# Will this change to a Trainium2 kernel pass its check?

The kernel runs 3 model parts in a row (electra, cnx2, lstm) on the 8 cores of one Trainium2 chip. It is written with Tile and Bass and kept as a source tree under src/, which a build step joins into one file. The check builds it, runs it in the instruction-level simulator with the race detector on, and compares the outputs with a reference. The source before the change passes.

## The change

~~~diff
--- a/src/electra/loads.py
+++ b/src/electra/loads.py
@@ -16,15 +16,15 @@
     out = [Load("e_vec", a["e_vec"][:, i, :], ins[f"electra_{n}"].partition_broadcast(KEEP)) for i, n in enumerate(("b_o", "g_a", "b_a", "b_down", "g_m", "b_m"))]
     return out + [Load("e_brow", a["e_brow"][0:1, :], ins["electra_b_up"].unsqueeze(0))]
 def second(env):
-    a, ins, pid = env.arena, env.ins, env.pid["sp"]
-    x, res = ins["electra_x"], a["e_res"]
-    out = [Load("e_wo", a["e_wo"][:], ins["electra_w_o"].rearrange("(h e) d -> e h d", e=64)),
-           Load("e_res", res[0:WIN - HALO, :], x[bass.ds(pid * B_ROWS + 253, WIN - HALO), :]),
-           Load("e_res", res[WIN - HALO:WIN, :], x[bass.ds((pid * B_ROWS + 304) % 640, HALO), :]),
-           Load("e_res", res[WIN:KEEP, :], x[bass.ds(pid * A_ROWS, A_ROWS), :])]
+    a, ins = env.arena, env.ins
     up = ins["electra_w_up"].rearrange("(k p) c -> p k c", p=128)
-    out += [Load("e_wup", a["e_wup"][:, :, 1024 * h:1024 * h + 1024], up[:, :, 1024 * h:1024 * h + 1024]) for h in range(2)]
-    return out
+    return [Load("e_wo", a["e_wo"][:], ins["electra_w_o"].rearrange("(h e) d -> e h d", e=64)),
+            *[Load("e_wup", a["e_wup"][:, :, 1024 * h:1024 * h + 1024], up[:, :, 1024 * h:1024 * h + 1024]) for h in range(2)]]
+def residual(env):
+    x, res, pid = env.ins["electra_x"], env.arena["e_res"], env.pid["sp"]
+    return [Load("e_res", res[0:WIN - HALO, :], x[bass.ds(pid * B_ROWS + 253, WIN - HALO), :]),
+            Load("e_res", res[WIN - HALO:WIN, :], x[bass.ds((pid * B_ROWS + 304) % 640, HALO), :]),
+            Load("e_res", res[WIN:KEEP, :], x[bass.ds(pid * A_ROWS, A_ROWS), :])]
 def third(env):
     a, down = env.arena, env.ins["electra_w_down"].rearrange("(k p) c -> p k c", p=128)
     return [Load("e_wdown", a["e_wdown"][:, 8 * h:8 * h + 8, :], down[:, 8 * h:8 * h + 8, :]) for h in range(2)]
--- a/src/electra/qkv.py
+++ b/src/electra/qkv.py
@@ -8,9 +8,6 @@
     nc, a, ident = env.nc, env.arena, env.arena["ident"]
     pe, act, dve, hold = s.pe, s.act, s.dve, env.stream.hold
     copied, made = [], []
-    hold(nc.vector, "e_bqk", "e_bv")
-    b = dve(nc.vector.tensor_copy(out=a["e_bqk32"][:], in_=a["e_bqk"][:]))
-    s.note("e_bv32", (dve, dve(nc.vector.tensor_copy(out=a["e_bv32"][:], in_=a["e_bv"][:]))))
     def turn(t):
         hold(nc.tensor, "e_x", first=1 if t < 2 else None)
         ps = s.take((t % 2, 0)).bitcast(BF16)
@@ -47,7 +44,9 @@
         if t + 1 < TILES:
             turn(t + 1)
         qkv(t)
-    dve.hold(nc.vector, b)
+    hold(nc.vector, "e_bqk", "e_bv")
+    s.note("e_bv32", (dve, dve(nc.vector.tensor_copy(out=a["e_bv32"][:], in_=a["e_bv"][:]))))
+    dve.hold(nc.vector, dve(nc.vector.tensor_copy(out=a["e_bqk32"][:], in_=a["e_bqk"][:])))
     keep(slice(0, 512), 0, made[3])
     m = keep(slice(512, 640), 1, made[4])
     s.note("e_qk", (dve, m), (act, act.n))
--- a/src/schedule.py
+++ b/src/schedule.py
@@ -22,10 +22,11 @@
     issue(s, small, queue=env.nc.scalar)
     constants.build(env, s, 3072)
     exchange.hello(env, s)
+    issue(s, eloads.second(env))
     env.read_core_index()
     env.stream.issue_pool(s, eloads.rows(env), columns.loads(env, "e_stage", eloads.vectors(env)), cloads.small(env, 0), cloads.small(env, 1), lloads.state(env))
     wide, thin = lloads.w_in(env), lloads.w_back(env)
-    issue(s, eloads.second(env) + mixed(wide[0:5], thin[0:10]))
+    issue(s, eloads.residual(env) + mixed(wide[0:5], thin[0:10]))
     qkv.run(env, s)
     attend.run(env, s)
     rows.between(env, s, lloads.w_back(env, "pool")[10:28])
~~~

## Review

The diff moves the e_wo and e_wup loads before read_core_index, splits off residual, and moves two bias copies in qkv.py. Which source files hold the stream, the arena and the schedule?

~~~text
$ wc -l src/*
    1 src/NAME
  206 src/build.py
   10 src/cnx2/config.py
   69 src/cnx2/conv.py
   76 src/cnx2/ffn.py
   47 src/cnx2/finish.py
   46 src/cnx2/layer.py
   10 src/cnx2/loads.py
   17 src/cnx2/plan.py
   26 src/cnx2/prepare.py
   35 src/cnx2/response.py
   27 src/common/arena.py
   22 src/common/columns.py
   30 src/common/constants.py
   17 src/common/env.py
   20 src/common/exchange.py
   16 src/common/fold.py
    5 src/common/heat.py
   45 src/common/lines.py
   16 src/common/map.py
   25 src/common/norm.py
   33 src/common/stream.py
    6 src/common/tables.py
   10 src/common/views.py
   93 src/electra/attend.py
    8 src/electra/config.py
   72 src/electra/ffn.py
   40 src/electra/leave.py
   30 src/electra/loads.py
   24 src/electra/plan.py
   60 src/electra/qkv.py
   51 src/electra/rows.py
    9 src/lstm/config.py
   63 src/lstm/layer.py
   30 src/lstm/loads.py
   22 src/lstm/plan.py
  166 src/lstm/post.py
   35 src/lstm/prepare.py
   68 src/lstm/recur.py
   34 src/lstm/rows.py
   13 src/main.py
   54 src/schedule.py
 1687 total
~~~

The listing showed 42 files, with src/schedule.py at 54 lines and src/common/stream.py at 33. src/schedule.py: in what order are loads issued, on which queues, and what stands before read_core_index?

~~~text
$ cat -n src/schedule.py | sed -n '1,54p'
1	from src.cnx2 import layer as cnx2
2	from src.cnx2 import loads as cloads
3	from src.cnx2 import prepare as cprep
4	from src.common import columns, constants, exchange
5	from src.common.lines import section
6	from src.common.map import place
7	from src.electra import attend, ffn, leave, qkv, rows
8	from src.electra import loads as eloads
9	from src.lstm import layer as lstm
10	from src.lstm import loads as lloads
11	from src.lstm import prepare
12	from src.lstm import rows as lrows
13	def mixed(wide, thin):
14	    n, out = -(-len(thin) // len(wide)), []
15	    for i, load in enumerate(wide):
16	        out += [load, *thin[n * i:n * i + n]]
17	    return out
18	def electra(env, s):
19	    issue = env.stream.issue
20	    x, small = eloads.first(env)
21	    issue(s, x)
22	    issue(s, small, queue=env.nc.scalar)
23	    constants.build(env, s, 3072)
24	    exchange.hello(env, s)
25	    env.read_core_index()
26	    env.stream.issue_pool(s, eloads.rows(env), columns.loads(env, "e_stage", eloads.vectors(env)), cloads.small(env, 0), cloads.small(env, 1), lloads.state(env))
27	    wide, thin = lloads.w_in(env), lloads.w_back(env)
28	    issue(s, eloads.second(env) + mixed(wide[0:5], thin[0:10]))
29	    qkv.run(env, s)
30	    attend.run(env, s)
31	    rows.between(env, s, lloads.w_back(env, "pool")[10:28])
32	    issue(s, eloads.third(env) + cloads.weights(env, 0) + mixed(cloads.weights(env, 1), thin[28:34]) + mixed(wide[5:], thin[34:]) + lloads.initial(env),
33	          gate=s.board["e_mixR"][0])
34	    marks = rows.mix_out(env, s)
35	    hid = ffn.up(env, s, marks)
36	    cprep.cols(env, s, 1, (2, 0))
37	    prepare.initial(env, s, (2, 1))
38	    cprep.diagonals(env, s, 0, 3, 7)
39	    leave.turn(env, s, ffn.down(env, s, hid))
40	    return lloads.mlp_small(env) + lloads.mlp(env)
41	def run(env):
42	    place(env.arena)
43	    constants.identity(env)
44	    with section(env, "main") as s:
45	        left = electra(env, s)
46	        cnx2.run(env, s, left)
47	        posts = lstm.run(env, s)
48	        banks = [b[:] for b in env.arena.banks]
49	        for line in (s.pe, s.act, s.dve):
50	            s.done(line, line.n, *banks)
51	    leave.store(env)
52	    lrows.store(env)
53	    for p in posts:
54	        p.store()
~~~

schedule.py showed the x loads, small loads on the scalar queue, constants.build, exchange.hello, read_core_index at line 25, then the pool loads and eloads.second at line 28. stream.py: how are counts and holds assigned per load?

~~~text
$ cat -n src/common/stream.py | sed -n '1,33p'
1	RING = 12
2	LOADED = 16
3	class Load:
4	    def __init__(self, name, dst, src):
5	        self.name, self.dst, self.src = name, dst, src
6	class Stream:
7	    def __init__(self, env):
8	        self.env, self.at, self.own, self.here = env, 0, 0, {}
9	        self.ring = [env.tc.alloc_semaphore(f"load{i}") for i in range(RING)]
10	    def issue(self, s, loads, queue=None, gate=None):
11	        eng = queue or self.env.nc.sync
12	        if gate and loads:
13	            gate[0].hold(eng, gate[1])
14	        for load in loads:
15	            slot, turn = self.at % RING, self.at // RING
16	            self.at += 1
17	            if turn:
18	                eng.wait_ge(self.ring[slot], LOADED * turn)
19	            self.start(s, eng, load, self.ring[slot], LOADED * (turn + 1))
20	    def issue_pool(self, s, *groups):
21	        for group in groups:
22	            self.own += 1
23	            sem = self.env.tc.alloc_semaphore(f"pload{self.own}")
24	            for load in group:
25	                self.start(s, self.env.nc.gpsimd, load, sem, LOADED * len(group))
26	    def start(self, s, eng, load, sem, count):
27	        eng.dma_start(out=load.dst, in_=load.src).then_inc(sem, LOADED)
28	        self.here.setdefault(load.name, {})[sem.num] = (sem, count)
29	        s.done_at.setdefault((sem, count), []).append(self.env.arena[load.name][:])
30	    def hold(self, engine, *names, first=None):
31	        for name in names:
32	            for sem, count in [*self.here[name].values()][:first]:
33	                engine.wait_ge(sem, count)
~~~

The diff rewrites part of the loads in src/electra/loads.py. That file before the change: which tiles do first, rows, second and third load, and with which keys?

~~~text
$ cat -n src/electra/loads.py | sed -n '1,30p'
1	from concourse import bass
2	from src.common.stream import Load
3	from src.electra.config import A_ROWS, B_ROWS, HALO, KEEP, WIN
4	def first(env):
5	    a, ins = env.arena, env.ins
6	    x = ins["electra_x"].rearrange("(t p) d -> p t d", p=128)
7	    kp = lambda n: ins[f"electra_w_{n}"].rearrange("(k p) c -> p k c", p=128)
8	    return [Load("e_x", a["e_x"][:, 0:2, :], x[:, 0:2, :]), Load("e_x", a["e_x"][:, 2:5, :], x[:, 2:5, :])], [
9	        Load("e_wqk", a["e_wqk"][:, :, 0:64], kp("q")), Load("e_wqk", a["e_wqk"][:, :, 64:128], kp("k")), Load("e_wv", a["e_wv"][:], kp("v")),
10	        *[Load("e_bqk", a["e_bqk"][64 * i:64 * i + 64, :], ins[f"electra_b_{n}"].unsqueeze(1)) for i, n in enumerate("qk")],
11	        Load("e_bv", a["e_bv"][:], ins["electra_b_v"].unsqueeze(1))]
12	def vectors(env):
13	    return [env.ins[f"electra_{n}"] for n in ("g_a", "b_a", "g_m", "b_m")]
14	def rows(env):
15	    a, ins = env.arena, env.ins
16	    out = [Load("e_vec", a["e_vec"][:, i, :], ins[f"electra_{n}"].partition_broadcast(KEEP)) for i, n in enumerate(("b_o", "g_a", "b_a", "b_down", "g_m", "b_m"))]
17	    return out + [Load("e_brow", a["e_brow"][0:1, :], ins["electra_b_up"].unsqueeze(0))]
18	def second(env):
19	    a, ins, pid = env.arena, env.ins, env.pid["sp"]
20	    x, res = ins["electra_x"], a["e_res"]
21	    out = [Load("e_wo", a["e_wo"][:], ins["electra_w_o"].rearrange("(h e) d -> e h d", e=64)),
22	           Load("e_res", res[0:WIN - HALO, :], x[bass.ds(pid * B_ROWS + 253, WIN - HALO), :]),
23	           Load("e_res", res[WIN - HALO:WIN, :], x[bass.ds((pid * B_ROWS + 304) % 640, HALO), :]),
24	           Load("e_res", res[WIN:KEEP, :], x[bass.ds(pid * A_ROWS, A_ROWS), :])]
25	    up = ins["electra_w_up"].rearrange("(k p) c -> p k c", p=128)
26	    out += [Load("e_wup", a["e_wup"][:, :, 1024 * h:1024 * h + 1024], up[:, :, 1024 * h:1024 * h + 1024]) for h in range(2)]
27	    return out
28	def third(env):
29	    a, down = env.arena, env.ins["electra_w_down"].rearrange("(k p) c -> p k c", p=128)
30	    return [Load("e_wdown", a["e_wdown"][:, 8 * h:8 * h + 8, :], down[:, 8 * h:8 * h + 8, :]) for h in range(2)]
~~~

The diff moves the e_bqk32 and e_bv32 copies in src/electra/qkv.py. That file before the change: where is e_bqk32 read, by which engines, and behind which hold?

~~~text
$ cat -n src/electra/qkv.py | sed -n '1,60p'
1	from concourse import mybir
2	from concourse.alu_op_type import AluOpType as Op
3	from src.common.arena import BF16
4	from src.common.heat import heat
5	from src.electra.config import TILES
6	Act = mybir.ActivationFunctionType
7	def run(env, s):
8	    nc, a, ident = env.nc, env.arena, env.arena["ident"]
9	    pe, act, dve, hold = s.pe, s.act, s.dve, env.stream.hold
10	    copied, made = [], []
11	    hold(nc.vector, "e_bqk", "e_bv")
12	    b = dve(nc.vector.tensor_copy(out=a["e_bqk32"][:], in_=a["e_bqk"][:]))
13	    s.note("e_bv32", (dve, dve(nc.vector.tensor_copy(out=a["e_bv32"][:], in_=a["e_bv"][:]))))
14	    def turn(t):
15	        hold(nc.tensor, "e_x", first=1 if t < 2 else None)
16	        ps = s.take((t % 2, 0)).bitcast(BF16)
17	        for k in range(4):
18	            mm = nc.tensor.transpose(ps[:, 128 * k:128 * k + 128], a["e_x"][:, t, 128 * k:128 * k + 128], ident[:])
19	        mark = pe(mm)
20	        out, src = a["e_xT"][:, :, 128 * t:128 * t + 128], ps[:, 0:512].rearrange("p (k c) -> p k c", k=4)
21	        if t % 2 == 0:
22	            pe.hold(nc.vector, mark)
23	            copied.append((dve, dve(nc.vector.tensor_copy(out=out, in_=src))))
24	        else:
25	            pe.hold(nc.scalar, mark)
26	            copied.append((act, act(nc.scalar.activation(out, src, Act.Copy))))
27	        s.give((t % 2, 0), *copied[t])
28	    def qkv(t):
29	        copied[t][0].hold(nc.tensor, copied[t][1])
30	        cols = slice(128 * t, 128 * t + 128)
31	        qk, v = a.banks[2][:, t // 4, 128 * (t % 4):128 * (t % 4) + 128], a.banks[3][:, 0, 64 * t:64 * t + 64]
32	        for k in range(4):
33	            nc.tensor.matmul(qk, lhsT=a["e_wqk"][:, k, :], rhs=a["e_xT"][:, k, cols], start=k == 0, stop=k == 3)
34	        for k in range(4):
35	            mm = nc.tensor.matmul(v, lhsT=a["e_xT"][:, k, cols], rhs=a["e_wv"][:, k, :], start=k == 0, stop=k == 3)
36	        made.append(pe(mm))
37	    def keep(cols, i, mark):
38	        width = cols.stop - cols.start
39	        pe.hold(nc.vector, mark)
40	        m = dve(nc.vector.tensor_scalar(out=a["e_qT"][:, cols], in0=a.banks[2][0:64, i, 0:width], scalar1=a["e_bqk32"][0:64, :], scalar2=0.125, op0=Op.add, op1=Op.mult))
41	        dve.hold(nc.scalar, m)
42	        s.give((2, i), act, act(nc.scalar.activation(a["e_kT"][:, cols], a.banks[2][64:128, i, 0:width], Act.Identity, bias=a["e_bqk32"][64:128, :])))
43	        return m
44	    turn(0)
45	    hold(nc.tensor, "e_wqk", "e_wv")
46	    for t in range(TILES):
47	        if t + 1 < TILES:
48	            turn(t + 1)
49	        qkv(t)
50	    dve.hold(nc.vector, b)
51	    keep(slice(0, 512), 0, made[3])
52	    m = keep(slice(512, 640), 1, made[4])
53	    s.note("e_qk", (dve, m), (act, act.n))
54	    m = dve(nc.vector.tensor_copy(out=a["e_v"][:], in_=a.banks[3][:, 0, 0:320].rearrange("p (t e) -> p t e", t=TILES)))
55	    s.give((3, 0), dve, m)
56	    s.note("e_v", (dve, m))
57	    heat(env, s.take((3, 1)), 4)
58	    s.done(pe, made[4], "e_x", "e_wqk", "e_xT", "e_wv")
59	    s.done(dve, dve.n, "e_xT", "e_bqk", "e_bqk32", "e_bv")
60	    s.done(act, act.n, "e_xT", "e_bqk32")
~~~

Those lines showed a ring of 12 semaphores whose reuse waits on the queue's engine, per-key counts in stream.here, holds waiting for the counts under a key (all of them, or the leading ones where first is given), e_bqk32 made by the vector engine and read in keep by vector and scalar. Hazards to check: memory shared by e_wo or e_wup early, ring count or queue blocking, scalar count on the ring, bias ordering, pid. map.py: how is memory placed?

~~~text
$ cat -n src/common/map.py | sed -n '1,16p'
1	from src.cnx2 import plan as cnx2
2	from src.common import constants
3	from src.electra import plan as electra
4	from src.lstm import plan as lstm
5	def place(a):
6	    small = a.stack(0, constants.PLAN + cnx2.CONSTS + cnx2.SHARED + lstm.CONSTS)
7	    weights = a.stack(small, electra.WEIGHTS)
8	    assert a.stack(small, lstm.MLP + lstm.POST_ROWS) <= weights
9	    kept = a.stack(weights, electra.KEPT + cnx2.MAIL + cnx2.KEPT)
10	    state = a.stack(kept, lstm.STATE)
11	    bridge = a.stack(state, electra.CONSTS + electra.BRIDGE)
12	    work = max(a.stack(bridge, electra.FRONT), a.stack(bridge, electra.BACK), a.stack(state, cnx2.WORK))
13	    cweights = a.stack(work, cnx2.WEIGHTS)
14	    assert a.stack(work, lstm.POST) <= cweights
15	    end = a.stack(cweights, lstm.RECUR)
16	    print("arena:", a.base, small, weights, kept, state, bridge, work, cweights, end)
~~~

The placement is to be read from the plan of each part. electra/plan.py: in which lists do e_wo, e_wup, e_res, e_bqk, e_bqk32, e_bv and e_bv32 lie?

~~~text
$ cat -n src/electra/plan.py | sed -n '1,24p'
1	from src.common.arena import BF16, F32
2	from src.electra.config import D, E, HEADS, KEEP
3	WEIGHTS = [
4	    ("e_wqk", (128, 4, 128), BF16), ("e_wv", (128, 4, 64), BF16), ("e_wo", (64, HEADS, D), BF16),
5	    ("e_wup", (128, 4, 2048), BF16), ("e_wdown", (128, 16, D), BF16),
6	    ("e_brow", (128, 2048), BF16),
7	]
8	CONSTS = [
9	    ("e_bqk", (128, 1), BF16), ("e_bqk32", (128, 1), F32), ("e_bv", (64, 1), BF16), ("e_bv32", (64, 1), F32),
10	    ("e_vec", (KEEP, 6, D), BF16),
11	    ("e_res", (KEEP, D), BF16), ("e_stage", (16, 128), BF16), ("col_a", (128, 16), F32),
12	]
13	BRIDGE = [
14	    ("e_mixT", (64, 648), BF16), ("e_mixR", (64, HEADS, KEEP), BF16), ("e_x1", (KEEP, D), F32), ("e_bias", (KEEP, D), F32), ("e_mv", (KEEP, 8), F32),
15	]
16	FRONT = [
17	    ("e_x", (128, 5, D), BF16), ("e_xT", (128, 4, 640), BF16), ("e_qT", (64, 640), BF16), ("e_kT", (64, 640), BF16),
18	    ("e_v", (128, 5, E), BF16), ("e_p", (128, 2, 640), BF16), ("e_pT", (128, 2, 5, 128), BF16), ("e_max", (128, 8), F32), ("e_sum", (128, 8), F32),
19	]
20	BACK = [
21	    ("e_t", (KEEP, D), F32), ("e_stats", (KEEP, 24), F32), ("e_nx", (KEEP, D), BF16),
22	    ("e_nT", (128, 4, KEEP), BF16), ("e_hid", (128, 16, KEEP), BF16),
23	]
24	KEPT = [("e_y0", (KEEP, D), BF16), ("e_y0all", (KEEP, HEADS, D), BF16)]
~~~

constants.build runs between the x loads and the moved weights. constants.py: which tiles does it write, and on which engine?

~~~text
$ cat -n src/common/constants.py | sed -n '1,30p'
1	from concourse import bass, masks
2	from src.common.arena import BF16, F32
3	from src.common.heat import heat
4	PLAN = [
5	    ("ident", (128, 128), BF16), ("ones", (128, 128), BF16), ("mean32", (128, 128), F32), ("part", (128, 32), BF16), ("heat", (128, 512), BF16),
6	    ("half", (128, 4), F32), ("eps5", (128, 1), F32), ("eps6", (128, 1), F32), ("edge", (128, 2), F32), ("edges", (128, 9), F32), ("warm", (1, 32), F32), ("hello", (1, 8), F32),
7	]
8	def identity(env):
9	    masks.make_identity(env.nc, env.arena["ident"][:])
10	def build(env, s, hid):
11	    nc, a = env.nc, env.arena
12	    values = (("ones", 1.0), ("heat", 0.0), ("part", 1 / 128), ("mean32", 1 / hid), ("eps5", 1e-5), ("eps6", 1e-6))
13	    for name, value in values:
14	        s.note(name, (s.dve, s.dve(nc.vector.memset(a[name][:], value))))
15	    s.dve(nc.vector.memset(a["half"][:, 0:2], -0.5))
16	    s.note("half", (s.dve, s.dve(nc.vector.memset(a["half"][:, 2:4], 0.5))))
17	    s.done(s.dve, s.dve.n, "half", "ones", "heat", "part", "mean32", "eps5", "eps6")
18	    s.need(nc.tensor, "ones", "heat")
19	    heat(env, s.take((0, 1)), 9)
20	    nc.gpsimd.memset(a["edges"][:], 1.0)
21	    z = s.pool(nc.gpsimd.memset(a["e_brow"][:], 0.0))
22	    s.pool.hold(nc.gpsimd, z)
23	    nc.gpsimd.memset(a["edges"][:, 0:1], 0.0)
24	    z = s.pool(nc.gpsimd.memset(a["edges"][:, 8:9], 0.0))
25	    s.pool.hold(nc.gpsimd, z)
26	    s.note("edges", (s.pool, z))
27	def edge_masks(env, s):
28	    m = s.pool(env.nc.gpsimd.tensor_copy(out=env.arena["edge"][:], in_=env.arena["edges"][:, bass.ds(env.pid["pool"], 2)]))
29	    s.note("edge", (s.pool, m))
30	    s.done(s.pool, m, "edge", "edges")
~~~

read_core_index sets env.pid, which residual reads. env.py: which engines read the index?

~~~text
$ cat -n src/common/env.py | sed -n '1,17p'
1	from src.common.arena import Arena
2	from src.common.lines import Line
3	from src.common.stream import Stream
4	class Env:
5	    def __init__(self, tc, ins, outs):
6	        self.tc, self.nc, self.outs = tc, tc.nc, outs
7	        self.ins = {k: v[:] if hasattr(v, "name") else v for k, v in ins.items()}
8	        self.arena = Arena(tc.nc)
9	        self.lines = [Line(tc, n) for n in ("pe", "act", "dve", "pool")]
10	        self.transfers = []
11	        self.stream = Stream(self)
12	        self.warmed = 0
13	        self.pid = {}
14	    def read_core_index(self):
15	        self.pid = {"sp": self.nc.sync.partition_id(), "pool": self.nc.gpsimd.partition_id()}
16	    def eps(self, value, rows):
17	        return self.arena[{1e-5: "eps5", 1e-6: "eps6"}[value]][0:rows, :]
~~~

map.py and plan.py put e_wo and e_wup in WEIGHTS above the small constants, with lstm.MLP and POST_ROWS stacked over the same start, and e_res in CONSTS under cnx2.WORK. The users of the moved tiles over src/: which lines read or write them, and behind which holds?

~~~text
$ grep -rnE 'e_wo\b|e_wup|e_res|e_bv32|e_bqk|e_bv\b' src
src/electra/rows.py:14:    env.stream.hold(nc.gpsimd, "e_res", "e_vec")
src/electra/rows.py:15:    s.note("e_x1", (pool, pool(nc.gpsimd.tensor_tensor(out=x1[:], in0=a["e_res"][:], in1=vec[:, 0, :], op=Op.add))))
src/electra/rows.py:17:    s.done(pool, pool.n, "e_res", "e_bias")
src/electra/rows.py:38:    env.stream.hold(nc.tensor, "e_wo")
src/electra/rows.py:43:            mm = nc.tensor.matmul(ps, lhsT=a["e_mixR"][:, h, :], rhs=a["e_wo"][:, h, HALF * half:HALF * half + HALF], start=h == 0, stop=h == HEADS - 1)
src/electra/rows.py:45:    s.done(pe, pe.n, "e_mixR", "e_wo")
src/electra/plan.py:4:    ("e_wqk", (128, 4, 128), BF16), ("e_wv", (128, 4, 64), BF16), ("e_wo", (64, HEADS, D), BF16),
src/electra/plan.py:5:    ("e_wup", (128, 4, 2048), BF16), ("e_wdown", (128, 16, D), BF16),
src/electra/plan.py:9:    ("e_bqk", (128, 1), BF16), ("e_bqk32", (128, 1), F32), ("e_bv", (64, 1), BF16), ("e_bv32", (64, 1), F32),
src/electra/plan.py:11:    ("e_res", (KEEP, D), BF16), ("e_stage", (16, 128), BF16), ("col_a", (128, 16), F32),
src/electra/ffn.py:32:    env.stream.hold(nc.tensor, "e_brow", "e_wup")
src/electra/ffn.py:40:                mm = nc.tensor.matmul(ps, lhsT=a["e_wup"][:, k, 128 * m:128 * m + 128], rhs=a["e_nT"][:, k, :], start=False, stop=k == 3)
src/electra/ffn.py:47:    s.done(pe, pe.n, "e_wup", "e_brow", "e_nT")
src/electra/loads.py:10:        *[Load("e_bqk", a["e_bqk"][64 * i:64 * i + 64, :], ins[f"electra_b_{n}"].unsqueeze(1)) for i, n in enumerate("qk")],
src/electra/loads.py:11:        Load("e_bv", a["e_bv"][:], ins["electra_b_v"].unsqueeze(1))]
src/electra/loads.py:20:    x, res = ins["electra_x"], a["e_res"]
src/electra/loads.py:21:    out = [Load("e_wo", a["e_wo"][:], ins["electra_w_o"].rearrange("(h e) d -> e h d", e=64)),
src/electra/loads.py:22:           Load("e_res", res[0:WIN - HALO, :], x[bass.ds(pid * B_ROWS + 253, WIN - HALO), :]),
src/electra/loads.py:23:           Load("e_res", res[WIN - HALO:WIN, :], x[bass.ds((pid * B_ROWS + 304) % 640, HALO), :]),
src/electra/loads.py:24:           Load("e_res", res[WIN:KEEP, :], x[bass.ds(pid * A_ROWS, A_ROWS), :])]
src/electra/loads.py:26:    out += [Load("e_wup", a["e_wup"][:, :, 1024 * h:1024 * h + 1024], up[:, :, 1024 * h:1024 * h + 1024]) for h in range(2)]
src/electra/attend.py:62:        kept[n] = dve(nc.vector.tensor_scalar(out=mix[:, at:at + 128], in0=mx, scalar1=a["e_bv32"][:], scalar2=None, op0=Op.add))
src/electra/attend.py:92:    s.done(dve, dve.n, "e_max", "e_sum", "e_bv32", "e_mixT")
src/electra/qkv.py:11:    hold(nc.vector, "e_bqk", "e_bv")
src/electra/qkv.py:12:    b = dve(nc.vector.tensor_copy(out=a["e_bqk32"][:], in_=a["e_bqk"][:]))
src/electra/qkv.py:13:    s.note("e_bv32", (dve, dve(nc.vector.tensor_copy(out=a["e_bv32"][:], in_=a["e_bv"][:]))))
src/electra/qkv.py:40:        m = dve(nc.vector.tensor_scalar(out=a["e_qT"][:, cols], in0=a.banks[2][0:64, i, 0:width], scalar1=a["e_bqk32"][0:64, :], scalar2=0.125, op0=Op.add, op1=Op.mult))
src/electra/qkv.py:42:        s.give((2, i), act, act(nc.scalar.activation(a["e_kT"][:, cols], a.banks[2][64:128, i, 0:width], Act.Identity, bias=a["e_bqk32"][64:128, :])))
src/electra/qkv.py:59:    s.done(dve, dve.n, "e_xT", "e_bqk", "e_bqk32", "e_bv")
src/electra/qkv.py:60:    s.done(act, act.n, "e_xT", "e_bqk32")
~~~

e_res is read by gpsimd behind hold (rows.py 14), e_wo and e_wup by tensor behind holds (rows.py 38, ffn.py 32), and e_bv32 at attend.py 62. lstm/loads.py: which tiles do state, w_in, w_back and mlp, the loads near the moved ones, write?

~~~text
$ cat -n src/lstm/loads.py | sed -n '1,30p'
1	from concourse import bass
2	from src.common import columns
3	from src.common.stream import Load
4	from src.lstm.config import BATCH, CT, SLOTS, UNITS, V
5	def state(env):
6	    a, ins, u0 = env.arena, env.ins, env.pid["pool"] * UNITS
7	    return [Load("l_h0", a["l_h0"][:], ins["lstm_h0"]),
8	            *[Load("l_c0", a["l_c0"][BATCH * j:BATCH * j + BATCH, :], ins["lstm_c0"][:, bass.ds(u0 + V * j, V)]) for j in range(CT)]]
9	def initial(env):
10	    a, b_in = env.arena, env.ins["lstm_b_in"].rearrange("(g u) -> g u", g=4)[:, bass.ds(env.pid["sp"] * UNITS, UNITS)]
11	    return [Load("l_bin", a["l_bin"][:], b_in.partition_broadcast(128))]
12	def w_in(env):
13	    src = env.ins["lstm_w_in"].rearrange("(k p) (g u) -> p k g u", p=128, g=4)[:, :, :, bass.ds(env.pid["sp"] * UNITS, UNITS)]
14	    return [Load("l_win", env.arena["l_win"][:, 6 * h:6 * h + 6, g, :], src[:, 6 * h:6 * h + 6, g, :]) for g in range(4) for h in range(2)]
15	def w_back(env, queue="sp"):
16	    src = env.ins["lstm_w_back"].rearrange("(r s q) (g u) -> s g r q u", r=8, s=SLOTS, q=16, g=4)[:, :, :, :, bass.ds(env.pid[queue] * UNITS, UNITS)]
17	    return [Load("l_wback", env.arena["l_wback"][:, s, g, :], src[s, g]) for s in range(SLOTS) for g in range(4)]
18	def mlp_small(env):
19	    a, ins = env.arena, env.ins
20	    out = columns.loads(env, "l_stage", [ins[f"lstm_{n}"] for n in ("g_m", "b_m", "b_mup")])
21	    out += [Load("l_bo", a["l_bo"][:], ins["lstm_b_o"].partition_broadcast(128)), Load("l_bmd", a["l_bmd"][:], ins["lstm_b_mdown"].partition_broadcast(128))]
22	    return out
23	def mlp(env):
24	    a, ins = env.arena, env.ins
25	    wo = ins["lstm_w_o"].rearrange("(r s q) c -> r q s c", r=8, s=SLOTS, q=16)
26	    out = [Load("l_wo", a["l_wo"][16 * r:16 * r + 16, :, :], wo[r]) for r in range(8)]
27	    up = ins["lstm_w_mup"].rearrange("(k p) c -> p k c", p=128)
28	    out += [Load("l_wmup", a["l_wmup"][:, 3 * h:3 * h + 3, :], up[:, 3 * h:3 * h + 3, :]) for h in range(4)]
29	    down = ins["lstm_w_mdown"].rearrange("(m p) c -> p m c", p=128)
30	    return out + [Load("l_wmdown", a["l_wmdown"][:, m, :], down[:, m, :]) for m in range(3)]
~~~

map.py stacks lstm MLP and POST_ROWS on the start of WEIGHTS. lstm/plan.py: which tiles lie in MLP and POST_ROWS, over e_wo and e_wup, and which in STATE, CONSTS and RECUR?

~~~text
$ cat -n src/lstm/plan.py | sed -n '1,22p'
1	from src.common.arena import BF16, F32
2	from src.lstm.config import BATCH, CT, H, MID, ROWS, SLOTS, STEPS, UNITS, V
3	RECUR = [("l_win", (128, SLOTS, 4, UNITS), BF16), ("l_wback", (128, SLOTS, 4, UNITS), BF16)]
4	MLP = [("l_wmup", (128, SLOTS, MID), BF16), ("l_wmdown", (128, 3, H), BF16), ("l_wo", (128, SLOTS, UNITS), BF16)]
5	CONSTS = [
6	    ("l_bin", (128, 4, UNITS), BF16), ("l_bo", (128, UNITS), BF16), ("l_bmd", (128, UNITS), BF16), ("l_stage", (27, 128), BF16),
7	    ("l_col", (128, 27), F32), ("l_colb", (128, 27), BF16), ("l_bmup", (128, 3), F32),
8	]
9	STATE = [
10	    ("l_h0", (BATCH, H), BF16), ("l_h0p", (BATCH, H), BF16), ("l_c0", (128, V), BF16), ("l_hT", (128, STEPS + 1, SLOTS * BATCH), BF16),
11	    ("l_if", (128, 2, 2 * V), F32), ("l_o", (128, 2, V), F32), ("l_gc", (128, 2 * V), F32), ("l_m", (128, 2 * V), F32), ("l_tc", (128, V), F32),
12	    ("l_h", (128, V), BF16), ("l_hs", (V, 2, 128), BF16),
13	]
14	POST_ROWS = [
15	    ("l_y1r", (128, 3, 768), BF16), ("l_tr", (128, SLOTS, ROWS), BF16), ("l_xall", (128, 2, 8, UNITS), BF16), ("l_nT", (128, 2, SLOTS, ROWS), BF16),
16	]
17	POST = [
18	    ("l_xres", (128, 2, UNITS), F32), ("l_xo", (128, 3, UNITS), F32), ("l_xs", (128, UNITS), BF16),
19	    ("l_stats", (128, 24), F32), ("l_mv", (128, 2, 8), F32), ("l_nx", (128, H), BF16),
20	    ("l_hid", (128, 3, ROWS), BF16), ("l_psend", (128, H), BF16), ("l_precv", (128, 3, 8, UNITS), BF16),
21	    ("l_own", (128, UNITS), BF16), ("l_out", (128, 3, 8, UNITS), BF16),
22	]
~~~

lstm/plan.py named l_wmup, l_wmdown, l_wo and the POST_ROWS tiles over the start of WEIGHTS, and lstm/loads.py showed w_in, w_back, state and initial write none of them. How the detector judges a wait met late and what partition_id does stayed unread.

## Verdict

1. The change issues e_wo and both e_wup halves before read_core_index, e_res after it, and moves the e_bqk32 and e_bv32 copies behind the QKV loop.
2. Ring: eight loads in first take slots 0 to 7. Before, second took 8 to 11, 0 and 1: e_wo 8, e_res 9 to 11, e_wup 0 and 1 at count 32. Now e_wo has 8, e_wup 9 and 10, e_res 11, then 0 and 1 at 32. Six loads either way, so later slots stand still. stream.py 17 to 19 waits for a slot's previous load; hold (30 to 33) uses the recorded counts, so the readers in rows.py 14, 38 and ffn.py 32 follow.
3. Memory: plan.py stacks e_wo and e_wup apart from e_brow, which constants.py 21 clears. lstm MLP and POST_ROWS share those bytes; the loads read from lstm/loads.py before mlp do not write them.
4. Core index: second no longer reads pid; residual does, after read_core_index.
5. Biases: e_bv32 is copied first, e_bqk32 last, and the vector engine waits for the latter's mark before keep; scalar waits for keep's mark m. attend.py 62 follows in vector order.
6. Weighing most, and open: the detector's rule for the later bias wait at 16 on slots 5 to 7, possibly already refilled. e_wo's hold on slot 8 likely meets the same situation, so it likely passes. partition_id also stayed unread.

Forecast: passes.

## The check

~~~text
tile_stack_electra_cnx2_lstm.py: 40 modules, 1522 lines
Relative error of output 0 in the simulator: 4.167e-03
Relative error of output 1 in the simulator: 5.174e-03
Relative error of output 2 in the simulator: 6.087e-03
1 passed
~~~

## What the pass rests on

The changed kernel passed, with relative errors of 4.167e-03 to 6.087e-03 on the three outputs; the run did not say why. The moved e_bqk32 copy now stands directly before its reader in keep. Is the wait between them what guards that read? The copy stays, its wait goes.

The vector engine writes e_bqk32 with a tensor_copy and then, in keep, reads it as the pointer scalar of tensor_scalar. The changed line wraps the copy in dve.hold, so the vector engine waits for the copy's own mark. Without that wait, keep waits only for made[3] on the pe line, which the tensor engine reaches without the copy, so no semaphore wait orders the read behind the write. The race detector should report a data race (RaceCondition) on e_bqk32 between the two vector instructions; scalar's read stays behind mark m.

~~~diff
--- a/src/electra/qkv.py
+++ b/src/electra/qkv.py
@@ -46,7 +46,7 @@
         qkv(t)
     hold(nc.vector, "e_bqk", "e_bv")
     s.note("e_bv32", (dve, dve(nc.vector.tensor_copy(out=a["e_bv32"][:], in_=a["e_bv"][:]))))
-    dve.hold(nc.vector, dve(nc.vector.tensor_copy(out=a["e_bqk32"][:], in_=a["e_bqk"][:])))
+    dve(nc.vector.tensor_copy(out=a["e_bqk32"][:], in_=a["e_bqk"][:]))
     keep(slice(0, 512), 0, made[3])
     m = keep(slice(512, 640), 1, made[4])
     s.note("e_qk", (dve, m), (act, act.n))
~~~

The detector should raise RaceCondition on e_bqk32 between the vector tensor_copy and the tensor_scalar in keep at its first call, likely on more than one core, and the outputs should not be compared.

~~~text
tile_stack_electra_cnx2_lstm.py: 40 modules, 1522 lines
E   concourse.bass_interp.WorkerRaceCondition: Worker process crashed during simulation: 1 (exit code 1), 2 (exit code 1), 3 (exit code 1), 4 (exit code 1), 5 (exit code 1), 6 (exit code 1), 7 (exit code 1), 8 (exit code 1)
E   Worker 1 raised bass_rust.RaceCondition: Single-core race (core 0)
E   READ(timed_kernel/e_bqk32_158) without proper synchronization with prior op WRITE(timed_kernel/e_bqk32_158) which is DVE instruction #13, but this READ is only synchronized with DVE instructions through #10.
E   Prior Instruction I-429 : DVE TensorCopy out=[dt.float32@timed_kernel/e_bqk32_158_set:[[1, 128], [1, 1]]] in=[dt.bfloat16@timed_kernel/e_bqk_157_set:[[1, 128], [1, 1]]]  update:S[dve]++1 layer=timed_kernel
E   Current Instruction I-431 : DVE TensorScalarPtr wait:S[pe]>=9 out=[dt.bfloat16@timed_kernel/e_qT_172_set:[[640, 64], [1, 512]]] in=[dt.float32@pair2_set:[[1024, 64], [1, 512]], dt.float32@timed_kernel/e_bqk32_158_set:[[1, 64], [1, 1]], 0.125] op0=AluOpType.add reverse0=False op1=AluOpType.mult reverse1=False apply_transpose=False is_tensor_scalar_addr=False is_scalar_tensor_tensor=False is_tensor_tensor_scan=False negate_second_output=False  update:S[dve]++1 layer=timed_kernel
E   Prior WRITE AP: PhysicalAccessPattern(ap=[[1, 128], [1, 1]], offset=0, dtype=dt.float32, dynamic_ap_info=None, memref='timed_kernel/e_bqk32_158', memsetref='timed_kernel/e_bqk32_158_set', shape_register=None, bass_ap=None)
E   Current READ AP: PhysicalAccessPattern(ap=[[1, 64], [1, 1]], offset=0, dtype=dt.float32, dynamic_ap_info=None, memref='timed_kernel/e_bqk32_158', memsetref='timed_kernel/e_bqk32_158_set', shape_register=None, bass_ap=None)
E   Shadow view of prior WRITE:102
E   Shadow view of current READ:112
E   Prior Instruction Traceback:
E     File "test_sim_stack_electra_cnx2_lstm.py", line 1161, in test_tile_stack_electra_cnx2_lstm
E       _rtest()
E     File "test_sim_stack_electra_cnx2_lstm.py", line 867, in test_tile_stack_electra_cnx2_lstm
E       _ret = tile_stack_electra_cnx2_lstm_kernel(tc, ins, outs)
E     File "src/main.py:13, in tile_stack_electra_cnx2_lstm_kernel
E       schedule__run(common_env__Env(tc, ins, outs))
E     File "src/schedule.py:46, in schedule__run
E       left = schedule__electra(env, s)
E     File "src/schedule.py:30, in schedule__electra
E       electra_qkv__run(env, s)
E     File "src/electra/qkv.py:49, in electra_qkv__run
E       dve(nc.vector.tensor_copy(out=a["e_bqk32"][:], in_=a["e_bqk"][:]))
E   Current Instruction Traceback:
E     File "test_sim_stack_electra_cnx2_lstm.py", line 1161, in test_tile_stack_electra_cnx2_lstm
E       _rtest()
E     File "test_sim_stack_electra_cnx2_lstm.py", line 867, in test_tile_stack_electra_cnx2_lstm
E       _ret = tile_stack_electra_cnx2_lstm_kernel(tc, ins, outs)
E     File "src/main.py:13, in tile_stack_electra_cnx2_lstm_kernel
E       schedule__run(common_env__Env(tc, ins, outs))
E     File "src/schedule.py:46, in schedule__run
E       left = schedule__electra(env, s)
E     File "src/schedule.py:30, in schedule__electra
E       electra_qkv__run(env, s)
E     File "src/electra/qkv.py:50, in electra_qkv__run
E       keep(slice(0, 512), 0, made[3])
E     File "src/electra/qkv.py:37, in keep
E       m = dve(nc.vector.tensor_scalar(out=a["e_qT"][:, cols], in0=a.banks[2][0:64, i, 0:width], scalar1=a["e_bqk32"][0:64, :], scalar2=0.125, op0=electra_qkv__Op.add, op1=electra_qkv__Op.mult))
E   caused by RuntimeError: in instruction I-431: OpDebugInfo(OpDebugInfoData { op_name: None, tensorizer_id: None, filename: Some("tile_stack_electra_cnx2_lstm.py"), lineno: Some(997), bass_funcname: Some("electra_qkv__run.<locals>.keep"), kernel_name: Some("test_tile_stack_electra_cnx2_lstm:timed_kernel"), 
E   (The other workers' errors are in this exception's `raised`, and on stderr.)
1 failed
~~~

## Why

In the changed src/electra/qkv.py, the vector engine waits for the dve mark of its e_bqk32 copy before keep reads that tile as scalar1. With this wait the kernel passed. With the wait alone removed and the copy kept, the run ended in RaceCondition: keep's TensorScalarPtr read e_bqk32, written by DVE instruction 13, while synchronized only through 10, its printed wait being on pe. The early e_wo and e_wup loads keep their holds in rows.py and ffn.py, and residual follows read_core_index, which sets env.pid; no run isolates those parts, nor the later hold on e_bqk and e_bv. In the source before the change and in these runs, the e_bqk32 copy, before or after the QKV loop, held with a dve wait between it and keep; after the loop without that wait it failed.

Read before the verdict: src/schedule.py:1-54, src/common/stream.py:1-33, src/electra/loads.py:1-30, src/electra/qkv.py:1-60, src/common/map.py:1-16, src/electra/plan.py:1-24, src/common/constants.py:1-30, src/common/env.py:1-17, src/lstm/loads.py:1-30, src/lstm/plan.py:1-22.
